# Will this change to a Trainium2 kernel pass its check?

The kernel runs 3 model parts in a row (internvit, dcn, santa) on the 8 cores of one Trainium2 chip. It is written with Tile and Bass and kept as a source tree under src/, which a build step joins into one file. The check builds it, runs it in the instruction-level simulator with the race detector on, and compares the outputs with a reference. The source before the change passes.

## The change

~~~diff
--- a/src/dcn/cross0.py
+++ b/src/dcn/cross0.py
@@ -1,7 +1,7 @@
 import concourse.bass as bass
 from src.dcn import config as cfg
 from src.dcn import weights
-from src.common.pe import accumulate
+from src.common.pe import accumulate, warm
 from src.common.types import ACT, ALU, BF16, P
 def product(k, f, bank, w, rhs, n):
     for m in range(2):
@@ -56,6 +56,7 @@
     pp = k.arena.pp
     with k.flows.section("dcn_first") as f:
         const = weights.columns(k, f, d, pp[0][:, 0, :].bitcast(BF16))
+        f.finish(f.pe.tick(warm(k, pp[1][:, 0, :], 36)), k.c.ones, pp[1])
         a = First(k, f, d, d.parts[0])
         a.cross(const)
         a.deep(const)
--- a/src/dcn/cross1.py
+++ b/src/dcn/cross1.py
@@ -2,7 +2,7 @@
 from src.dcn.cross0 import product, share
 from src.dcn.rows import turn_own
 from src.internvit.feed import down
-from src.internvit.mlp import share as vit_share
+from src.internvit.mlp import share_b
 from src.common.norm import statistics
 from src.common.pe import accumulate, turn
 from src.common.types import ACT, ALU, LOG_EXP, P
@@ -52,21 +52,21 @@
         out, _ = share(k, f, d.parts[1])
         out, shared = share(k, f, d.parts[2], *out)
         done = down(k, f, m, pp[3], None, range(8))
-        turned = turn_own(k, f, m.y0A, m.y0rA, pp[0][:, 0, :], *out)
         f.finish(done, m.hid, pp[3], k.stream.slot("down0"), k.stream.slot("down1"))
-        for o in (*out[2:], turned):
+        for o in out[2:]:
             f.finish(o, pp[0], pp[1])
         f.finish(a.read, d.cols2)
         f.finish(a.summed, pp[2], d.cols2)
         f.finish(a.kept, pp[2])
         f.finish(a.rows, k.c.identf)
-        f.finish(shared, k.stream.slot("d23"))
+        f.finish(shared, k.stream.slot("d23"), k.c.ident)
 def last_product(k, m):
     pp = k.arena.pp
     with k.flows.section("vit_last") as f:
         done = down(k, f, m, pp[3], None, range(8, 16))
         f.finish(done, m.hid, k.stream.slot("down2"), k.stream.slot("down3"))
-        vit_share(k, f, m, "B", pp[3], done, None)
+        share_b(k, f, m, pp[3], done)
+        f.finish(turn_own(k, f, m.y0A, m.y0rA, pp[0][:, 0, :]), pp[0])
 class PartB:
     def __init__(self, k, f, d, banks):
         self.d, self.b = d, Second(k, f, d, d.parts[1], *banks)
--- a/src/dcn/finish.py
+++ b/src/dcn/finish.py
@@ -34,8 +34,8 @@
     with k.flows.section("dcn_tokens") as f:
         bank = [pp[0][:, i, 0:P].bitcast(BF16).rearrange("p (m q) -> p m q", m=2) for i in range(2)]
         ready = normalize(k, f, d, p)
-        for b in range(2):
-            m, z = deep(k, f, d, p, b, pp[2][:, b, :], ready)
+        made = [deep(k, f, d, p, b, pp[2][:, b, :], ready) for b in range(2)]
+        for b, (m, z) in enumerate(made):
             f.pe.wait(m)
             t = f.pe.tick(turn(k, [bank[b][:, i, 0:96] for i in range(2)], blocks(p.y1[0:96, b, :], 2)))
             f.dve.wait(m)
--- a/src/internvit/half_b.py
+++ b/src/internvit/half_b.py
@@ -18,16 +18,16 @@
     with k.flows.section("vit_half_b") as f:
         xt, xb = prepare(k, f, v, m, pp[3][:, 1, :].bitcast(BF16).rearrange("p (k q) -> p k q", k=8))
         a = Half(k, f, v, m, "A", pp[0][:, 1, 0:128], f.dve)
-        bank = pp[0][:, 0, :].rearrange("p (k q) -> p k q", k=8)
+        banks = [pair[:, 0, 0:256].rearrange("p (k q) -> p k q", k=4) for pair in (pp[0], pp[3])]
         f.dve.wait(xb)
-        between = {2: [lambda: a.project(bank, range(0, 4))], 4: [lambda: a.project(bank, range(4, 8)), a.residual], 7: [a.mean]}
-        att.stage(f, 3, False, v.mixb, between)
+        half = lambda i: [lambda: a.project(banks[i], range(4 * i, 4 * i + 4)), lambda: a.residual(range(4 * i, 4 * i + 4))]
+        att.stage(f, 3, False, v.mixb, {2: half(0), 4: half(1), 7: [a.mean]})
         k.stream.issue(f, "d23", xt)
         a.center()
         att.invert(f, 3, 0)
         a.variance(lambda: att.invert(f, 3, 1))
         att.divide(f, 3, v.mixb)
-        f.pe.tick(warm(k, pp[3][:, 0, :], 60))
+        f.pe.tick(warm(k, pp[3][:, 0, :], 96))
         a.finish()
         a.carry()
         f.finish(att.mixfree[1], v.mixb, v.rc, pp[1])
--- a/src/internvit/mlp.py
+++ b/src/internvit/mlp.py
@@ -2,7 +2,7 @@
 from src.internvit import config as cfg
 from src.internvit.feed import Up, down
 from src.internvit.norm2 import Half
-from src.common.types import ALU, GELU, LOG_EXP, wide
+from src.common.types import ACT, ALU, GELU, LOG_EXP, wide
 def first(k, v, m, fold):
     nc, pp = k.nc, k.arena.pp
     k.pid = nc.vector.partition_id()
@@ -14,7 +14,7 @@
             up.part(g)
             up.gelu(g)
             if g == 0:
-                k.stream.issue(f, "sd0", up.done[0])
+                k.stream.issue(f, "su2", up.done[0])
             if g == 1:
                 o = b.project(pp[3][:, 0, :].rearrange("p (k q) -> p k q", k=8))
                 f.finish(o, v.gotB, k.stream.slot("wo0"), k.stream.slot("wo1"))
@@ -35,7 +35,7 @@
         f.finish(b.carried, m.rsB, m.cB, m.x2B, v.xb, m.db)
         f.finish(up.out[3], pp[0], pp[1])
         done = down(k, f, m, pp[2], up.out)
-        share(k, f, m, "A", pp[2], done, b.carried)
+        share_a(k, f, m, pp[2], done, b.carried)
         f.finish(done, m.hid, *(k.stream.slot(f"down{j}") for j in range(4)))
 def second_up(k, m, beside):
     pp = k.arena.pp
@@ -50,17 +50,31 @@
 def used_up(k, flag):
     with k.flows.section("vit_used_up") as f:
         f.finish(f.pool.tick(k.nc.gpsimd.memset(flag[:], 1.0)), flag)
-def share(k, f, m, h, pair, done, carried):
+def share_a(k, f, m, pair, done, carried):
     nc = k.nc
     out = pair[:].rearrange("p b (m q) -> p (b m) q", m=4)
     ls = wide(k.late.block(cfg.N + "ls_m", cfg.KB), cfg.OWN)
-    c, x2, s = (getattr(m, n + h) for n in ("c", "x2", "s"))
+    c, x2, s = m.cA, m.x2A, m.sA
     f.dve.wait(done, carried)
     f.finish(f.dve.tick(nc.vector.tensor_mul(s[:], out[:, :, 64:128], ls)), s)
     t = f.dve.tick(nc.vector.tensor_mul(c[:], out[:, :, 0:64], ls))
     f.dve.wait(t)
     o = f.dve.tick(nc.vector.tensor_add(c[:], c[:], x2[:]))
     f.finish(o, c, x2, pair, k.late.cols)
+def share_b(k, f, m, pair, done):
+    nc, dve, act = k.nc, [], []
+    for bank in (0, 1):
+        mine, his = slice(4 * bank, 4 * bank + 4), range(4 - 4 * bank, 8 - 4 * bank)
+        out = [pair[:, i, :].rearrange("p (m q) -> p m q", m=4) for i in (bank, 1 - bank)]
+        f.dve.wait(done, *act)
+        ls = wide(k.late.block(cfg.N + "ls_m", cfg.KB)[:, mine], cfg.OWN)
+        dve.append(f.dve.tick(nc.vector.tensor_mul(m.cB[:, mine, :], out[0][:, :, 0:64], ls)))
+        f.act.wait(done, *dve[:bank])
+        for i, j in enumerate(his):
+            ins = nc.scalar.activation(m.sB[:, j, :], out[1][:, i, 64:128], ACT.Identity, scale=k.late.col(cfg.N + "ls_m", j))
+        act.append(f.act.tick(ins))
+    f.finish(dve[1], m.cB, pair, k.late.cols)
+    f.finish(act[1], m.sB, pair, k.late.cols)
 def total_a(k, m):
     with k.flows.section("vit_total_A") as f:
         for p, q in PARTS.items():
@@ -70,6 +84,10 @@
         ins = f.dve.tick(k.nc.vector.tensor_tensor(m.y0A[:], m.cA[:], m.gA[:], ALU.add))
         f.finish(ins, m.y0A, m.cA, m.gA)
 def total_b(k, m):
+    add = k.nc.gpsimd.tensor_tensor
     with k.flows.section("vit_total_B") as f:
-        f.finish(f.pool.tick(k.nc.gpsimd.tensor_tensor(m.y0B[:], m.cB[:], m.gB[:], ALU.add)), m.cB, m.gB, m.y0B)
+        t = f.pool.tick(add(m.cB[:], m.cB[:], m.x2B[:], ALU.add))
+        f.finish(t, m.x2B)
+        f.pool.wait(t)
+        f.finish(f.pool.tick(add(m.y0B[:], m.cB[:], m.gB[:], ALU.add)), m.cB, m.gB, m.y0B)
 
--- a/src/internvit/norm2.py
+++ b/src/internvit/norm2.py
@@ -1,7 +1,7 @@
 from src.internvit import config as cfg
 from src.common.norm import center, column_sums, inverse_root
 from src.common.pe import accumulate
-from src.common.types import P, wide
+from src.common.types import ALU, P, wide
 class Half:
     def __init__(self, k, f, v, m, name, stats, helper):
         self.k, self.f, self.v, self.m, self.stats, self.helper = k, f, v, m, stats, helper
@@ -14,19 +14,20 @@
     def project(self, bank, blocks=range(cfg.KB)):
         f, k = self.f, self.k
         w = [k.stream.view("wo0"), k.stream.view("wo1")]
-        for m in blocks:
-            ins = accumulate(k, bank[:, m, :], ((w[j // 4][:, j % 4, m * P : (m + 1) * P], self.got[:, j, :]) for j in range(cfg.KB)))
+        for i, m in enumerate(blocks):
+            ins = accumulate(k, bank[:, i, :], ((w[j // 4][:, j % 4, m * P : (m + 1) * P], self.got[:, j, :]) for j in range(cfg.KB)))
         self.projected, self.bank = f.pe.tick(ins), bank
         return self.projected
-    def residual(self):
+    def residual(self, blocks=range(cfg.KB)):
         f, nc, v = self.f, self.k.nc, self.v
         f.dve.wait(self.projected)
-        m = f.dve.tick(nc.vector.tensor_mul(self.c[:], self.bank, self.wide("ls_a")))
-        f.dve.wait(m)
-        self.x2m = f.dve.tick(nc.vector.tensor_add(self.x2[:], self.c[:], v.xb[:, :, self.s]))
+        for i, m in enumerate(blocks):
+            ins = nc.vector.scalar_tensor_tensor(self.x2[:, m, :], self.bank[:, i, :], self.k.late.col(cfg.N + "ls_a", m), v.xb[:, m, self.s], ALU.mult, ALU.add)
+        self.x2m = f.dve.tick(ins)
         self.helper.wait(self.x2m)
         copy = nc.scalar.copy if self.helper is f.act else self.helper.eng.tensor_copy
-        self.xhm = self.helper.tick(copy(self.xh[:], self.x2[:]))
+        b = slice(blocks[0], blocks[-1] + 1)
+        self.xhm = self.helper.tick(copy(self.xh[:, b, :], self.x2[:, b, :]))
     def mean(self):
         self.summed = column_sums(self.k, self.f, self.stats[:, 0:64], self.xh, self.xhm)
     def center(self):
--- a/src/santa/up.py
+++ b/src/santa/up.py
@@ -39,6 +39,7 @@
             work()
     for j in range(12, 16):
         norm.block(j)
+    k.stream.ready(f.pe, "su3")
     out = []
     for bank in range(4):
         for m in (2 * bank, 2 * bank + 1):
~~~

## Review

The diff moves weight issues and tile releases across several sections. In src/internvit/mlp.py the stream name issued after group 0 changes from sd0 to su2, and b.carried, x2B and the sections that end them matter. How does the file stand before the change, and which sections hold the affected tiles?

~~~text
$ cat -n src/internvit/mlp.py | sed -n '1,78p'
1	from src.dcn.parts import COLUMNS as PARTS
2	from src.internvit import config as cfg
3	from src.internvit.feed import Up, down
4	from src.internvit.norm2 import Half
5	from src.common.types import ALU, GELU, LOG_EXP, wide
6	def first(k, v, m, fold):
7	    nc, pp = k.nc, k.arena.pp
8	    k.pid = nc.vector.partition_id()
9	    with k.flows.section("vit_mlp_a") as f:
10	        nc.scalar.preload_act_table_set(GELU)
11	        b = Half(k, f, v, m, "B", pp[3][:, 1, 0:128], f.dve)
12	        up = Up(k, f, m, "A")
13	        for g in range(4):
14	            up.part(g)
15	            up.gelu(g)
16	            if g == 0:
17	                k.stream.issue(f, "sd0", up.done[0])
18	            if g == 1:
19	                o = b.project(pp[3][:, 0, :].rearrange("p (k q) -> p k q", k=8))
20	                f.finish(o, v.gotB, k.stream.slot("wo0"), k.stream.slot("wo1"))
21	                b.residual()
22	            if g == 2:
23	                b.mean()
24	                b.center()
25	        nc.scalar.preload_act_table_set(LOG_EXP)
26	        b.variance()
27	        b.finish()
28	        b.carry()
29	        fold(f)
30	        nc.scalar.preload_act_table_set(GELU)
31	        f.finish(up.done[3], m.hA, *(k.stream.slot(f"up{j}") for j in range(4)))
32	        f.finish(b.rsm, pp[3], k.c.eps6)
33	        f.finish(b.sqm, m.xhB)
34	        f.finish(b.varied, m.xhB, m.sqB, m.rsB, k.c.ones)
35	        f.finish(b.carried, m.rsB, m.cB, m.x2B, v.xb, m.db)
36	        f.finish(up.out[3], pp[0], pp[1])
37	        done = down(k, f, m, pp[2], up.out)
38	        share(k, f, m, "A", pp[2], done, b.carried)
39	        f.finish(done, m.hid, *(k.stream.slot(f"down{j}") for j in range(4)))
40	def second_up(k, m, beside):
41	    pp = k.arena.pp
42	    with k.flows.section("vit_up_b") as f:
43	        beside(f)
44	        up = Up(k, f, m, "B")
45	        for g in range(4):
46	            up.part(g)
47	            up.gelu(g)
48	        f.finish(up.done[3], m.hB, *(k.stream.slot(f"up{j}") for j in range(4)))
49	        f.finish(up.out[3], m.hid, k.late.cols, pp[0], pp[1])
50	def used_up(k, flag):
51	    with k.flows.section("vit_used_up") as f:
52	        f.finish(f.pool.tick(k.nc.gpsimd.memset(flag[:], 1.0)), flag)
53	def share(k, f, m, h, pair, done, carried):
54	    nc = k.nc
55	    out = pair[:].rearrange("p b (m q) -> p (b m) q", m=4)
56	    ls = wide(k.late.block(cfg.N + "ls_m", cfg.KB), cfg.OWN)
57	    c, x2, s = (getattr(m, n + h) for n in ("c", "x2", "s"))
58	    f.dve.wait(done, carried)
59	    f.finish(f.dve.tick(nc.vector.tensor_mul(s[:], out[:, :, 64:128], ls)), s)
60	    t = f.dve.tick(nc.vector.tensor_mul(c[:], out[:, :, 0:64], ls))
61	    f.dve.wait(t)
62	    o = f.dve.tick(nc.vector.tensor_add(c[:], c[:], x2[:]))
63	    f.finish(o, c, x2, pair, k.late.cols)
64	def total_a(k, m):
65	    with k.flows.section("vit_total_A") as f:
66	        for p, q in PARTS.items():
67	            y = getattr(m, "y0A" + p)
68	            ins = f.dve.tick(k.nc.vector.tensor_tensor(y[:], m.cA[:, :, q], m.gA[:, :, q], ALU.add))
69	            f.finish(ins, y)
70	        ins = f.dve.tick(k.nc.vector.tensor_tensor(m.y0A[:], m.cA[:], m.gA[:], ALU.add))
71	        f.finish(ins, m.y0A, m.cA, m.gA)
72	def total_b(k, m):
73	    with k.flows.section("vit_total_B") as f:
74	        f.finish(f.pool.tick(k.nc.gpsimd.tensor_tensor(m.y0B[:], m.cB[:], m.gB[:], ALU.add)), m.cB, m.gB, m.y0B)
~~~

The old share reads x2B and ends it at line 63, and line 17 issues sd0. In the changed mlp.py su2 takes that place. From the diff's names issue, su2, su3, sd0, slot and ready: who issues, marks and consumes each stream piece across src/?

~~~text
$ grep -rnE 'stream\.(issue|ready|slot|view)|"(su|sd)[0-9]|su\{|sd\{|def (issue|ready|slot|view)' src
src/internvit/norm2.py:16:        w = [k.stream.view("wo0"), k.stream.view("wo1")]
src/internvit/feed.py:11:        w = [k.stream.view(f"up{g // 2 * 2 + i}") for i in range(2)]
src/internvit/feed.py:26:        w = k.stream.view(f"down{j // 4}")
src/internvit/mlp.py:17:                k.stream.issue(f, "sd0", up.done[0])
src/internvit/mlp.py:20:                f.finish(o, v.gotB, k.stream.slot("wo0"), k.stream.slot("wo1"))
src/internvit/mlp.py:31:        f.finish(up.done[3], m.hA, *(k.stream.slot(f"up{j}") for j in range(4)))
src/internvit/mlp.py:39:        f.finish(done, m.hid, *(k.stream.slot(f"down{j}") for j in range(4)))
src/internvit/mlp.py:48:        f.finish(up.done[3], m.hB, *(k.stream.slot(f"up{j}") for j in range(4)))
src/internvit/half_b.py:25:        k.stream.issue(f, "d23", xt)
src/internvit/half_b.py:35:        f.finish(a.projected, k.stream.slot("wo0"), k.stream.slot("wo1"))
src/internvit/enter.py:10:        k.stream.issue(f, "d1")
src/dcn/cross0.py:19:        m = product(k, f, self.z[0], k.stream.view("c0"), self.rhs, 8)
src/dcn/cross0.py:31:        m = product(k, f, self.z[1], k.stream.view("d1"), self.rhs, 8)
src/dcn/cross0.py:40:    nc, pp, w, out = k.nc, k.arena.pp, k.stream.view("d23", 0), []
src/dcn/cross0.py:68:        f.finish(z0, k.stream.slot("c0"))
src/dcn/cross0.py:69:        f.finish(z1, k.stream.slot("d1"))
src/dcn/cross0.py:74:        f.finish(shared, k.stream.slot("d23"), k.c.ident)
src/dcn/finish.py:14:    w3, out, r = k.stream.view("d23", 1), bank[0 : p.rows, 0:256], slice(0, p.rows)
src/dcn/finish.py:29:    f.finish(z, p.h2all, d.bn, d.bd3, k.c.ident, k.stream.slot("d23"))
src/dcn/finish.py:50:        f.finish(z, p.h2all, d.bn, d.bd3, k.stream.slot("d23"))
src/dcn/weights.py:6:        w = k.stream.view(key)
src/dcn/weights.py:7:        k.stream.ready(f.dve, key)
src/dcn/weights.py:9:        f.finish(m, k.stream.slot(key))
src/dcn/cross1.py:16:        z = product(k, f, self.z1, k.stream.view("c1"), lambda j: p.x1all[:, j // 2, j % 2, :], 16)
src/dcn/cross1.py:17:        f.finish(z, p.x1all, k.stream.slot("c1"))
src/dcn/cross1.py:56:        f.finish(done, m.hid, pp[3], k.stream.slot("down0"), k.stream.slot("down1"))
src/dcn/cross1.py:63:        f.finish(shared, k.stream.slot("d23"))
src/dcn/cross1.py:68:        f.finish(done, m.hid, k.stream.slot("down2"), k.stream.slot("down3"))
src/common/stream.py:11:    def slot(self, key):
src/common/stream.py:13:    def view(self, key, part=0):
src/common/stream.py:19:    def issue(self, flow, upto, credit=None):
src/common/stream.py:28:    def ready(self, lane, key):
src/santa/down.py:5:    w = [k.stream.view(f"sd{j}") for j in range(4)]
src/santa/config.py:7:    out = [(f"su{j}", [(rows("w_up")[:, 4 * j : 4 * j + 4, :], (4, 1024))]) for j in range(4)]
src/santa/config.py:8:    return out + [(f"sd{j}", [(rows("w_down")[:, 2 * j : 2 * j + 2, :], (2, 2048))]) for j in range(4)]
src/santa/mlp.py:11:        k.stream.issue(f, "sd3", rows)
src/santa/mlp.py:32:        f.end(s.h, k.c.identf, k.c.ident, *(k.stream.slot(f"su{j}") for j in range(4)), lanes=("pe",))
src/santa/mlp.py:40:        f.finish(z, s.hid, *(k.stream.slot(f"sd{j}") for j in range(4)))
src/santa/up.py:30:    w = [k.stream.view(f"su{j}") for j in range(4)]
~~~

The grep showed slot, view, issue and ready defined at src/common/stream.py lines 11 to 28, with sd0 issued at mlp.py line 17 and sd3 at src/santa/mlp.py line 11. How do issue and ready choose semaphores, counts, slots and queue order?

~~~text
$ cat -n src/common/stream.py | sed -n '1,60p'
1	class Stream:
2	    def __init__(self, tc, arena):
3	        self.arena = arena
4	        self.sems = [tc.alloc_semaphore(f"slot_{i}") for i in range(len(arena.ring))]
5	        self.keys, self.loads, self.slots, self.marks = [], {}, {}, {}
6	        self.next = 0
7	    def plan(self, loads, slots):
8	        for (key, parts), slot in zip(loads, slots, strict=True):
9	            self.keys.append(key)
10	            self.loads[key], self.slots[key] = parts, slot
11	    def slot(self, key):
12	        return self.arena.ring[self.slots[key]]
13	    def view(self, key, part=0):
14	        at = 0
15	        for i, (_, (a, b)) in enumerate(self.loads[key]):
16	            if i == part:
17	                return self.slot(key)[:, at : at + a * b].rearrange("p (a b) -> p a b", a=a)
18	            at += a * b
19	    def issue(self, flow, upto, credit=None):
20	        flow.sp.wait(credit)
21	        last = self.keys.index(upto)
22	        while self.next <= last:
23	            key = self.keys[self.next]
24	            for part, (src, _) in enumerate(self.loads[key]):
25	                self.marks[key] = flow.load(flow.sp, self.sems[self.slots[key]], self.view(key, part), src)
26	            flow.finish(self.marks[key], self.slot(key))
27	            self.next += 1
28	    def ready(self, lane, key):
29	        lane.wait(self.marks[key])
~~~

The order of pieces, their places in memory and the functions that the diff uses in flows and arena decide the hazards. Which lines in src/common define arena banks pp and tick?

~~~text
$ grep -rnE 'Stream\(|pieces|pp\b.*=|def (finish|end|tick|wait|section|warm|accumulate|turn|turn_own|column_sums)\b|vit_last|vit_total_B|total_b|last_product|x2B|arena\.[a-z_]+\(' src
src/internvit/norm2.py:42:    def finish(self):
src/internvit/feed.py:8:        self.banks = [k.arena.pp[g // 2][:, g % 2, :].rearrange("p (m q) -> p m q", m=4) for g in range(4)]
src/internvit/mlp.py:7:    nc, pp = k.nc, k.arena.pp
src/internvit/mlp.py:19:                o = b.project(pp[3][:, 0, :].rearrange("p (k q) -> p k q", k=8))
src/internvit/mlp.py:35:        f.finish(b.carried, m.rsB, m.cB, m.x2B, v.xb, m.db)
src/internvit/mlp.py:41:    pp = k.arena.pp
src/internvit/mlp.py:72:def total_b(k, m):
src/internvit/mlp.py:73:    with k.flows.section("vit_total_B") as f:
src/internvit/half_b.py:17:    pp = k.arena.pp
src/internvit/half_b.py:19:        xt, xb = prepare(k, f, v, m, pp[3][:, 1, :].bitcast(BF16).rearrange("p (k q) -> p k q", k=8))
src/internvit/half_b.py:21:        bank = pp[0][:, 0, :].rearrange("p (k q) -> p k q", k=8)
src/internvit/half_b.py:39:        f.end(pp[3], lanes=("pe",))
src/internvit/plan.py:49:    "x2B": ([8, 64], F32, 45056),
src/internvit/enter.py:8:    pp = k.arena.pp
src/internvit/enter.py:12:        vbank = [pp[2][:, i, :].rearrange("p (b c) -> p b c", b=4) for i in range(2)]
src/internvit/attend.py:74:            pieces = [(out[a, :].rearrange("p (n t) -> p t n", t=2), lambda ap: ap)]
src/internvit/attend.py:79:            pieces = [(cores[:, :, 0:24], by_core(1)), (cores[:, :, 24:48], by_core(0))]
src/internvit/attend.py:80:            pieces.append((cores[:, :, 48:64].rearrange("p s (q t) -> p s q t", t=2), rest))
src/internvit/attend.py:81:        for to, part in pieces:
src/internvit/ln1.py:37:    nc, c, pp = k.nc, k.c, k.arena.pp
src/internvit/ln1.py:83:        self.banks = [k.arena.pp[i][:].rearrange("p b (k q) -> p (b k) q", k=4) for i in (0, 3)]
src/schedule.py:14:    pp, tiles = k.arena.pp, arrivals(v, m, d, s)
src/schedule.py:57:    cross1.last_product(k, m)
src/schedule.py:60:    vmlp.total_b(k, m)
src/dcn/rows.py:2:def turn_own(k, f, y, rows, bank, *free):
src/dcn/cross0.py:40:    nc, pp, w, out = k.nc, k.arena.pp, k.stream.view("d23", 0), []
src/dcn/cross0.py:56:    pp = k.arena.pp
src/dcn/finish.py:33:    nc, pp, p = k.nc, k.arena.pp, d.parts[0]
src/dcn/finish.py:35:        bank = [pp[0][:, i, 0:P].bitcast(BF16).rearrange("p (m q) -> p m q", m=2) for i in range(2)]
src/dcn/finish.py:53:    pp = k.arena.pp
src/dcn/cross1.py:33:    def turn(self, *free):
src/dcn/cross1.py:45:    pp = k.arena.pp
src/dcn/cross1.py:64:def last_product(k, m):
src/dcn/cross1.py:65:    pp = k.arena.pp
src/dcn/cross1.py:66:    with k.flows.section("vit_last") as f:
src/dcn/cross1.py:81:    pp = k.arena.pp
src/common/params.py:15:    def turn(self, f, loaded, psum):
src/common/norm.py:19:def column_sums(k, f, out, x, ready):
src/common/arena.py:22:        self.pp = [nc.alloc_psum_tensor(f"pp{i}", [P, 2, 512], F32) for i in range(4)]
src/common/flow.py:7:    def tick(self, ins):
(53 lines in all)
~~~

stream.py lines 4 to 29 showed one semaphore per ring slot, marks per key taken at issue, and the credit wait on flow.sp. plan.py line 49 places x2B at 45056. Which tiles share x2B, cB, sB and y0B addresses?

~~~text
$ cat -n src/internvit/plan.py | sed -n '1,80p'
1	from src.common.types import BF16, F32
2	ENTER = {
3	    "xnT": ([8, 1024], BF16, 0),
4	    **{f"xs{i}": ([2, 1024], BF16, 16384 + 4096 * i) for i in range(4)},
5	    "rsb": ([2, 512], F32, 32768),
6	    "xl": ([1024], BF16, 36864),
7	    "pT": ([4, 512], BF16, 81920),
8	    "rc": ([512], F32, 86016),
9	    "wraw": ([3, 8, 128], BF16, 38912),
10	    "ws": ([3, 8, 128], BF16, 45056),
11	    "qa": ([2, 1024], BF16, 51200),
12	    "ka": ([2, 1024], BF16, 55296),
13	    "va": ([2, 8, 128], BF16, 59392),
14	    "srall": ([8, 128], BF16, 63488),
15	    "mixa": ([512], BF16, 63488),
16	    "mixb": ([512], BF16, 64512),
17	    "gotA": ([8, 64], BF16, 65536),
18	    "gotB": ([8, 64], BF16, 66560),
19	    "xo": ([1024], BF16, 67584),
20	    "xb": ([8, 128], F32, 69632),
21	    "lift": ([384], BF16, 69632),
22	    "head": ([384], BF16, 70400),
23	    "tail": ([384], F32, 71168),
24	    "sr": ([128], BF16, 72704),
25	    "bsel": ([8, 9], BF16, 72960),
26	    "rscol": ([8], F32, 73120),
27	    "lnv": ([1], F32, 73152),
28	    "t9": ([3, 3], BF16, 73184),
29	    "pk1": ([128], BF16, 73984),
30	    "gain": ([8], F32, 74496),
31	    "gb": ([2, 8], BF16, 74592),
32	    "cols1": ([64], F32, 74656),
33	    "cols1b": ([64], BF16, 74912),
34	    "brow": ([3, 128], BF16, 75168),
35	    "st6": ([2, 6], F32, 76000),
36	    "mr": ([3], F32, 76064),
37	    "mneg": ([2, 4, 72], BF16, 76512),
38	}
39	MLP = {
40	    "hA": ([2, 8, 64], BF16, 79872),
41	    "xhA": ([8, 64], BF16, 49152),
42	    "xhB": ([8, 64], BF16, 82944),
43	    "sqA": ([8, 64], BF16, 50176),
44	    "sqB": ([8, 64], BF16, 84992),
45	    "rsA": ([64], F32, 73728),
46	    "rsB": ([64], F32, 86272),
47	    "x2A": ([8, 64], F32, 40960),
48	    "cA": ([8, 64], F32, 43008),
49	    "x2B": ([8, 64], F32, 45056),
50	    "cB": ([8, 64], F32, 47104),
51	    "sA": ([8, 64], BF16, 49152),
52	    "sB": ([8, 64], BF16, 50176),
53	    "hid": ([16, 128], BF16, 51200),
54	    "y0AA": ([8, 24], BF16, 59392),
55	    "y0AB": ([8, 24], BF16, 59776),
56	    "y0AC": ([8, 16], BF16, 60160),
57	    "y0A": ([8, 64], BF16, 60416),
58	    "y0rA": ([512], BF16, 59392),
59	    "y0B": ([8, 64], BF16, 60416),
60	    "y0rB": ([512], BF16, 61440),
61	    "hB": ([2, 8, 64], BF16, 67584),
62	    "ob": ([8], F32, 77664),
63	    "db": ([8], F32, 77696),
64	    "gA": ([8, 64], BF16, 77824),
65	    "gB": ([8, 64], BF16, 78848),
66	}
~~~

The grep named src/schedule.py lines 57 and 60 for last_product and total_b. What section order runs, and which sections lie between vit_last and vit_total_B?

~~~text
$ cat -n src/schedule.py | sed -n '1,80p'
1	import concourse.bass as bass
2	from src.common.types import P
3	from src.dcn import cross0, cross1, finish, weights
4	from src.internvit import enter, half_b, ln1
5	from src.internvit import mlp as vmlp
6	from src.internvit.attend import Attend
7	from src.outputs import store
8	from src.santa import config as santa
9	from src.santa import mlp as smlp
10	from src.santa.down import reduce
11	from src.setup import arrivals, setup
12	def run(k):
13	    v, m, d, s = setup(k)
14	    pp, tiles = k.arena.pp, arrivals(v, m, d, s)
15	    att = Attend(k, v, (pp[0], pp[3]), [pp[2][:, i, :] for i in range(2)], [pp[1][:, i, :] for i in range(2)])
16	    ln1.padding(k, v)
17	    with k.x.line(len(tiles), [t[:] for t in tiles]) as line:
18	        internvit(k, line, v, m, d, s, att)
19	        dcn(k, line, m, d, s)
20	        tokens(k, line, m, d, s)
21	def internvit(k, line, v, m, d, s, att):
22	    ln1.statistics(k, v)
23	    line.gather(v.srall[0 : ln1.ROWS], v.sr[0 : ln1.ROWS], "R p c -> S p R c")
24	    enter.run(k, v, att)
25	    enter.to_owners(line, v.mixa, v.gotA)
26	    half_b.run(k, v, m, att)
27	    enter.to_owners(line, v.mixb, v.gotB)
28	    line.to_sibling(m.hA[:, 1], m.hA[:, 0])
29	    vmlp.first(k, v, m, lambda f: weights.fold(k, f))
30	    line.to_sibling(m.hB[:, 1], m.hB[:, 0])
31	    line.to_sibling(m.gA[:], m.sA[:])
32	    vmlp.second_up(k, m, lambda f: small_loads(k, f, d, s))
33	    vmlp.total_a(k, m)
34	    for p in d.parts:
35	        line.gather(p.yT, getattr(m, "y0A" + p.name), "R p j q -> S p R j q")
36	    vmlp.used_up(k, d.flag)
37	    line.meet(d.flags, d.flag)
38	def dcn(k, line, m, d, s):
39	    a, b, c = d.parts
40	    x1 = lambda p: line.gather(p.x1all, p.x1h, "R p m c -> S p R m c")
41	    d2 = lambda p: line.swap(p.d2got, p.d2p, "R p s c -> s p R c")
42	    st = lambda p: line.gather(p.stall[0 : p.rows], p.st[0 : p.rows], "R p b c -> S p R b c")
43	    h2 = lambda p: line.gather(p.h2all, p.h2, "R p c -> S p R c")
44	    cross0.run(k, d)
45	    for send in (x1, d2):
46	        send(a)
47	    for p in (b, c):
48	        x1(p)
49	    cross1.run_a(k, d, m)
50	    for send in (h2, st):
51	        send(a)
52	    for p in (b, c):
53	        d2(p)
54	    finish.run_a(k, d, s)
55	    line.gather(s.st3all[0 : a.rows], d.st3[0 : a.rows], "R p b c -> S p R b c")
56	    line.gather(s.yall, d.y1T, "R p m t -> S p R m t")
57	    cross1.last_product(k, m)
58	    line.to_sibling(m.gB[:], m.sB[:])
59	    line.to_first(rows(s, a), own_rows(s, m, "A"))
60	    vmlp.total_b(k, m)
61	def small_loads(k, f, d, s):
62	    b_down = k.ins[santa.N + "b_down"]
63	    own = [(s.bd[:, P * i : P * i + P], b_down[bass.ds(k.spid * P + 1024 * i, P)]) for i in range(2)]
64	    f.finish(weights.load_rows(k, f, d, *own), s.bd)
65	def rows(s, p):
66	    every = s.every1[p.name]
67	    return lambda r: every[0 : p.rows, r], p.y1[0 : p.rows], every
68	def own_rows(s, m, half):
69	    every = s.every0[half]
70	    return lambda r: every[:, r], getattr(m, "y0r" + half)[:], every
71	def tokens(k, line, m, d, s):
72	    a, b, c = d.parts
73	    smlp.run_up(k, s, d, m)
74	    line.to_first(own_rows(s, m, "B"))
75	    for what in ("1A", "0A", "0B"):
76	        store(k, s, what)
77	    line.gather(b.h2all, b.h2, "R p c -> S p R c")
78	    line.gather(b.stall[0 : b.rows], b.st[0 : b.rows], "R p b c -> S p R b c")
79	    cross1.run_c(k, d)
80	    line.gather(c.h2all, c.h2, "R p c -> S p R c")
~~~

The grep pointed at src/common/flow.py line 7 for tick and the diff calls f.finish and f.pe.tick with new tiles. How do finish, end and the section hold and release a tile and its lanes?

~~~text
$ cat -n src/common/flow.py | sed -n '1,80p'
1	from contextlib import contextmanager
2	ENGINES = ("pe", "act", "dve", "pool", "sp")
3	SETS = 3
4	class Lane:
5	    def __init__(self, eng, sem, section):
6	        self.eng, self.sem, self.section, self.n, self.seen = eng, sem, section, 0, {}
7	    def tick(self, ins):
8	        ins.then_inc(self.sem, 1)
9	        self.n += 1
10	        return (self.sem, self.n, self.section)
11	    def wait(self, *marks):
12	        for mark in marks:
13	            if mark is not None and mark[2] == self.section and self.seen.get(id(mark[0]), 0) < mark[1]:
14	                self.seen[id(mark[0])] = mark[1]
15	                self.eng.wait_ge(mark[0], mark[1])
16	class Flow:
17	    def __init__(self, done, lanes, section):
18	        self.done, self.lanes, self.section, self.loads = done, lanes, section, {}
19	        for name, lane in lanes.items():
20	            setattr(self, name, lane)
21	    def load(self, lane, sem, out, in_):
22	        lane.eng.dma_start(out=out, in_=in_).then_inc(sem, 16)
23	        self.loads[sem] = self.loads.get(sem, 0) + 16
24	        return (sem, self.loads[sem], self.section)
25	    def finish(self, mark, *tensors):
26	        self.done.setdefault(mark[:2], []).extend(t[:] for t in tensors)
27	    def end(self, *tensors, lanes=ENGINES):
28	        for name in lanes:
29	            if self.lanes[name].n:
30	                self.finish((self.lanes[name].sem, self.lanes[name].n), *tensors)
31	class Flows:
32	    def __init__(self, tc):
33	        nc = tc.nc
34	        self.tc, self.count = tc, 0
35	        self.engines = dict(pe=nc.tensor, act=nc.scalar, dve=nc.vector, pool=nc.gpsimd, sp=nc.sync)
36	        self.sems = [{e: tc.alloc_semaphore(f"{e}{i}") for e in ENGINES} for i in range(SETS)]
37	    @contextmanager
38	    def section(self, name):
39	        sems = self.sems[self.count % SETS]
40	        self.count += 1
41	        done = {}
42	        flow = Flow(done, {e: Lane(self.engines[e], sems[e], self.count) for e in ENGINES}, self.count)
43	        with self.tc.tile_critical(name=name, done=done):
44	            yield flow
45	            for lane in flow.lanes.values():
46	                if lane.n:
47	                    done.setdefault((lane.sem, lane.n), [])
48	            for sem, n in flow.loads.items():
49	                done.setdefault((sem, n), [])
~~~

plan.py and schedule.py gave the MLP tile offsets and section order; flow.py line 13 drops marks of other sections. Open hazards: the su3 load against its readers, x2B living until vit_total_B, turn_own beside y0B, bank shares in half_b and cross0, both deep passes. Where are slots planned, and who else lies around 45056?

~~~text
$ grep -rnE '\.plan\(|stream\.|ring|slots|, 4[4-7][0-9]{3}\)|def turn_own|turn\(k, |def warm|turned|free\)|y0rA|y0A\b' src
src/internvit/norm2.py:16:        w = [k.stream.view("wo0"), k.stream.view("wo1")]
src/internvit/feed.py:11:        w = [k.stream.view(f"up{g // 2 * 2 + i}") for i in range(2)]
src/internvit/feed.py:26:        w = k.stream.view(f"down{j // 4}")
src/internvit/mlp.py:17:                k.stream.issue(f, "sd0", up.done[0])
src/internvit/mlp.py:20:                f.finish(o, v.gotB, k.stream.slot("wo0"), k.stream.slot("wo1"))
src/internvit/mlp.py:31:        f.finish(up.done[3], m.hA, *(k.stream.slot(f"up{j}") for j in range(4)))
src/internvit/mlp.py:39:        f.finish(done, m.hid, *(k.stream.slot(f"down{j}") for j in range(4)))
src/internvit/mlp.py:48:        f.finish(up.done[3], m.hB, *(k.stream.slot(f"up{j}") for j in range(4)))
src/internvit/mlp.py:67:            y = getattr(m, "y0A" + p)
src/internvit/mlp.py:70:        ins = f.dve.tick(k.nc.vector.tensor_tensor(m.y0A[:], m.cA[:], m.gA[:], ALU.add))
src/internvit/mlp.py:71:        f.finish(ins, m.y0A, m.cA, m.gA)
src/internvit/half_b.py:8:    t = f.pe.tick(turn(k, [psum[:, j, :] for j in range(cfg.KB)], blocks(v.xo[:], cfg.KB)))
src/internvit/half_b.py:25:        k.stream.issue(f, "d23", xt)
src/internvit/half_b.py:35:        f.finish(a.projected, k.stream.slot("wo0"), k.stream.slot("wo1"))
src/internvit/plan.py:10:    "ws": ([3, 8, 128], BF16, 45056),
src/internvit/plan.py:49:    "x2B": ([8, 64], F32, 45056),
src/internvit/plan.py:50:    "cB": ([8, 64], F32, 47104),
src/internvit/plan.py:57:    "y0A": ([8, 64], BF16, 60416),
src/internvit/plan.py:58:    "y0rA": ([512], BF16, 59392),
src/internvit/enter.py:10:        k.stream.issue(f, "d1")
src/internvit/enter.py:34:        turned = k.late.turn(f, turn.out[7], pp[3][:, 1, :].bitcast(BF16))
src/internvit/enter.py:39:        att.max_unit(f, 0, 1, [turned])
src/internvit/enter.py:68:        f.finish(turned, v.cols1, v.cols1b)
src/internvit/ln1.py:84:        self.turned, self.out = {}, {}
src/internvit/ln1.py:94:        self.turned[b] = f.pe.tick(ins)
src/internvit/ln1.py:96:        lane.wait(self.turned[b])
src/internvit/ln1.py:99:            f.finish(self.turned[b], v.xs[i])
src/schedule.py:35:        line.gather(p.yT, getattr(m, "y0A" + p.name), "R p j q -> S p R j q")
src/dcn/rows.py:2:def turn_own(k, f, y, rows, bank, *free):
src/dcn/rows.py:4:    f.pe.wait(*free)
src/dcn/cross0.py:19:        m = product(k, f, self.z[0], k.stream.view("c0"), self.rhs, 8)
src/dcn/cross0.py:31:        m = product(k, f, self.z[1], k.stream.view("d1"), self.rhs, 8)
src/dcn/cross0.py:40:    nc, pp, w, out = k.nc, k.arena.pp, k.stream.view("d23", 0), []
src/dcn/cross0.py:68:        f.finish(z0, k.stream.slot("c0"))
src/dcn/cross0.py:69:        f.finish(z1, k.stream.slot("d1"))
src/dcn/cross0.py:74:        f.finish(shared, k.stream.slot("d23"), k.c.ident)
src/dcn/plan.py:10:    **parts("h1", lambda n, b: [2, 8 * n], BF16, 67584, 68352, 44544),
src/dcn/plan.py:38:    **parts("h2", lambda n, b: [8 * n], BF16, 43520, 43904, 44288),
src/dcn/finish.py:13:def deep(k, f, d, p, b, bank, ready, *free):
src/dcn/finish.py:14:    w3, out, r = k.stream.view("d23", 1), bank[0 : p.rows, 0:256], slice(0, p.rows)
(91 lines in all)
~~~

The output was cut at 40 of 91 lines: it named h1 of src/dcn/plan.py at 44544 and no line that plans the slots. x2B spans 45056 to 47104 and su3 is now late. Which attend.py lines use the pairs pp[0], pp[3]?

~~~text
$ grep -rnE 'bank|pair|def |between|wait\(|accumulate|matmul|free' src/internvit/attend.py
7:    def __init__(self, k, v, maxbufs, scorebanks, mixbanks):
8:        self.k, self.v, self.maxbufs, self.scorebanks, self.mixbanks = k, v, maxbufs, scorebanks, mixbanks
9:        self.units, self.free = 0, [None, None]
12:        self.row, self.mixfree, self.rcfree = {}, [None, None], None
13:    def max_unit(self, f, s, qb, after=()):
18:        f.pe.wait(self.free[u], *after)
20:            ins = nc.tensor.matmul(buf[:, j, :], v.qa[:, h, q : q + P], v.ka[:, h, 512 * j : 512 * j + 512], start=True, stop=True)
22:        f.dve.wait(m)
23:        self.free[u] = f.dve.tick(nc.vector.tensor_reduce(v.mneg[:, s % 2, qb, 64:65], buf[:], AX.XY, ALU.max, negate=True))
25:    def projected(self, f):
27:    def max_row(self, f, s):
32:        f.pe.wait(self.free[u], self.free[1 - u])
34:            ins = nc.tensor.matmul(buf[0:72, qb * P : (qb + 1) * P], v.mneg[:, s % 2, qb, :], self.k.c.ident[:], start=True, stop=True)
36:        f.dve.wait(m)
37:        self.free[u] = self.row[s] = f.dve.tick(nc.vector.tensor_copy(v.qa[64:65, h, half * cfg.HALF : (half + 1) * cfg.HALF], buf[64:65, 0:512]))
39:    def score(self, f, s, kb):
43:        f.pe.wait(self.row[s], self.exps.get(n - 2))
44:        bank = self.scorebanks[n % 2]
45:        m = f.pe.tick(nc.tensor.matmul(bank, v.ka[:, h, kb * P : (kb + 1) * P], v.qa[:, h, half * cfg.HALF : (half + 1) * cfg.HALF], start=True, stop=True))
46:        f.act.wait(m, self.read.get(n - RING))
47:        self.exps[n] = f.act.tick(nc.scalar.activation(v.pT[:, n % RING, :], bank, ACT.Exp))
49:    def mix(self, f, s, kb):
53:        f.pe.wait(self.exps[n], self.mixfree[s % 2] if kb == 0 else None)
54:        self.read[n] = f.pe.tick(nc.tensor.matmul(self.mixbanks[s % 2], v.va[:, h, kb, :], v.pT[:, n % RING, :], start=kb == 0, stop=kb == 7))
55:    def invert(self, f, s, step):
61:            f.act.wait(self.summed[s])
62:            self.log = f.act.tick(nc.scalar.activation(rc, self.mixbanks[s % 2][z, :], ACT.Ln))
64:            f.act.wait(self.log)
66:    def divide(self, f, s, out):
70:        f.dve.wait(self.inverse, self.summed[s])
72:        mix, rc = halves(self.mixbanks[s % 2][a, :]), halves(v.rc[a, :])
83:        self.mixfree[s % 2] = f.dve.tick(ins)
84:    def stage(self, f, s, ahead, before=None, between=None):
96:            for work in (between or {}).get(kb, ()):
~~~

attend.py lines 13 to 34 use the first pair list for max units and max rows, while score and mix use other banks. Whether stage 3 calls max units was not shown. The diff lengthens x2B and y0A: which other planned tiles have offsets in their byte ranges, and where are stream slots planned?

~~~text
$ grep -rnE '(F32|BF16|F8|FP8)[A-Z0-9]*, .*\b(4[4-6][0-9]{3}|5[7-9][0-9]{3}|6[01][0-9]{3})\b|\.plan\(|SLOTS|issue\(f, "sd3"|credit=|def run_up|, rows\)|ready\(' src
src/internvit/plan.py:10:    "ws": ([3, 8, 128], BF16, 45056),
src/internvit/plan.py:13:    "va": ([2, 8, 128], BF16, 59392),
src/internvit/plan.py:49:    "x2B": ([8, 64], F32, 45056),
src/internvit/plan.py:54:    "y0AA": ([8, 24], BF16, 59392),
src/internvit/plan.py:55:    "y0AB": ([8, 24], BF16, 59776),
src/internvit/plan.py:56:    "y0AC": ([8, 16], BF16, 60160),
src/internvit/plan.py:57:    "y0A": ([8, 64], BF16, 60416),
src/internvit/plan.py:58:    "y0rA": ([512], BF16, 59392),
src/internvit/plan.py:59:    "y0B": ([8, 64], BF16, 60416),
src/internvit/plan.py:60:    "y0rB": ([512], BF16, 61440),
src/dcn/rows.py:12:    f.finish(m, rows)
src/dcn/plan.py:8:    **parts("x1", lambda n, b: [2, 8 * n], F32, 57344, 63488, 62464),
src/dcn/plan.py:10:    **parts("h1", lambda n, b: [2, 8 * n], BF16, 67584, 68352, 44544),
src/dcn/plan.py:38:    **parts("h2", lambda n, b: [8 * n], BF16, 43520, 43904, 44288),
src/dcn/weights.py:7:        k.stream.ready(f.dve, key)
src/common/arena.py:4:SLOTS, SLOT_BYTES = 15, 8192
src/common/arena.py:6:LATE_SLOTS, LATE_AT = 4, 8192
src/common/arena.py:8:CONST_AT = RING_AT + SLOTS * SLOT_BYTES
src/common/arena.py:20:        self.ring = [self._at(f"ring{i}", [SLOT_BYTES // 2], BF16, RING_AT + i * SLOT_BYTES) for i in range(SLOTS)]
src/common/arena.py:21:        self.ring += [self._at(f"ring{SLOTS + i}", [SLOT_BYTES // 2], BF16, WORK_AT + LATE_AT + i * SLOT_BYTES) for i in range(LATE_SLOTS)]
src/common/stream.py:19:    def issue(self, flow, upto, credit=None):
src/common/stream.py:28:    def ready(self, lane, key):
src/setup.py:11:SLOTS = [*range(19), 0, 1, 9]
src/setup.py:17:    k.stream.plan(vit.loads(ins) + dcn.loads(ins) + santa.loads(ins), SLOTS)
src/setup.py:22:    more += [(s, over(f"santa_{n}", places, n)) for n, places in splan.OVER_SLOTS.items()]
src/santa/mlp.py:6:def run_up(k, s, d, vm):
src/santa/mlp.py:11:        k.stream.issue(f, "sd3", rows)
src/santa/plan.py:5:    "y2a0": ([128], BF16, 57344),
src/santa/plan.py:6:    "y2a1": ([128], BF16, 57600),
src/santa/plan.py:7:    "y2b0": ([128], BF16, 57856),
src/santa/plan.py:8:    "y2b1": ([128], BF16, 58112),
src/santa/plan.py:23:OVER_SLOTS = {
src/santa/up.py:17:    def __init__(self, k, f, s, spread, rows):
~~~

src/setup.py line 11 lists 22 slots ending 0, 1, 9, and arena.py line 21 lays late slots in work memory. In the printed offsets no santa or dcn tile starts inside x2B. The issue up to sd3 now also loads su3: what credit precedes it, and where does up.py read its weights?

~~~text
$ grep -rnE 'issue|rows( |\)|,)?.*=|pe\.(wait|tick)|w\[|for .*range|norm\.|work|accumulate|section|up\.|OVER|ring|spread' src/santa
src/santa/down.py:1:from src.common.pe import accumulate, warm
src/santa/down.py:5:    w = [k.stream.view(f"sd{j}") for j in range(4)]
src/santa/down.py:6:    for n in range(16):
src/santa/down.py:9:        f.pe.wait(free.get(n - 4))
src/santa/down.py:10:        z = f.pe.tick(accumulate(k, bank, ((w[j // 2][:, j % 2, m * P : (m + 1) * P], s.hid[:, j, :]) for j in range(8))))
src/santa/down.py:20:    with k.flows.section(f"santa_reduce{i}") as f:
src/santa/down.py:22:            f.finish(f.pe.tick(warm(k, pp[2][:, 0, :], 24)), pp[2], k.c.ones)
src/santa/down.py:25:            shares = [got[:, r, t] for r in range(8)] + [s.res[:, i, t]]
src/santa/down.py:26:            z = f.pe.tick(accumulate(k, o, ((x, k.c.ident[:]) for x in shares)))
src/santa/config.py:6:    rows = lambda n: ins[N + n].rearrange("(k p) c -> p k c", p=128)
src/santa/config.py:7:    out = [(f"su{j}", [(rows("w_up")[:, 4 * j : 4 * j + 4, :], (4, 1024))]) for j in range(4)]
src/santa/config.py:8:    return out + [(f"sd{j}", [(rows("w_down")[:, 2 * j : 2 * j + 2, :], (2, 2048))]) for j in range(4)]
src/santa/mlp.py:5:from src.santa.up import Norm, spread, up
src/santa/mlp.py:8:    with k.flows.section("santa_up") as f:
src/santa/mlp.py:10:        rows = spread(k, f, s, pp[2], part.product)
src/santa/mlp.py:11:        k.stream.issue(f, "sd3", rows)
src/santa/mlp.py:13:        banks = [pp[i // 2][:, i % 2, :].rearrange("p (m q) -> p m q", m=2) for i in range(4)]
src/santa/mlp.py:18:        f.sp.wait(norm.h[4])
src/santa/mlp.py:24:        for i in range(2):
src/santa/mlp.py:29:        f.finish(norm.last, pp[2], s.mv, s.st3all)
src/santa/mlp.py:30:        f.finish(norm.h[15], s.tt, s.rs, k.c.eps5)
src/santa/mlp.py:32:        f.end(s.h, k.c.identf, k.c.ident, *(k.stream.slot(f"su{j}") for j in range(4)), lanes=("pe",))
src/santa/mlp.py:35:    with k.flows.section("santa_down") as f:
src/santa/mlp.py:36:        banks = [pp[2 + i // 2][:, i % 2, :] for i in range(4)]
src/santa/mlp.py:40:        f.finish(z, s.hid, *(k.stream.slot(f"sd{j}") for j in range(4)))
src/santa/plan.py:11:OVER_Y = {"every0A": ([8, 512], BF16, 0)}
src/santa/plan.py:12:OVER_UP = {
src/santa/plan.py:23:OVER_SLOTS = {
src/santa/plan.py:28:    12: {f"every2{h}{i}": ([8, 128], BF16, 2048 * (2 * "ab".index(h) + i)) for h in "ab" for i in range(2)},
src/santa/up.py:4:def spread(k, f, s, bank, beside):
src/santa/up.py:6:    m = aggregate(k, f, [s.mv[0:96, b, :] for b in range(2)], [s.st3all[0:96, :, b, :] for b in range(2)])
src/santa/up.py:10:    f.pe.wait(m, r)
src/santa/up.py:11:    for i in range(2):
src/santa/up.py:12:        for b in range(2):
src/santa/up.py:15:    return f.pe.tick(ins)
src/santa/up.py:17:    def __init__(self, k, f, s, spread, rows):
src/santa/up.py:18:        self.k, self.f, self.s, self.spread, self.rows, self.h = k, f, s, spread, rows, {}
src/santa/up.py:22:        f.dve.wait(self.spread, self.h.get(j - 4))
src/santa/up.py:30:    w = [k.stream.view(f"su{j}") for j in range(4)]
src/santa/up.py:32:        return nc.tensor.matmul(banks[m // 2][:, m % 2, 0:192], w[j // 4][:, j % 4, m * P : (m + 1) * P], s.h[:, j, :], start=j == 0 and m % 2 == 0, stop=j == 15, skip_group_check=True)
(52 lines in all)
~~~

santa/mlp.py lines 10 and 11 take the credit from spread's mark, and up.py line 32 indexes w by j // 4; its loop was not shown, the body of spread only in part. In src/dcn/finish.py the diff makes both deep calls before the DVE waits for m: does deep share any tile between passes?

~~~text
$ cat -n src/dcn/finish.py | sed -n '1,62p'
1	from src.common.norm import aggregate, inverse_root
2	from src.common.pe import accumulate, blocks, turn
3	from src.common.types import ALU, BF16, P
4	def normalize(k, f, d, p):
5	    nc, r = k.nc, slice(0, p.rows)
6	    xp, mv, rs = p.xp[r], p.mv[r], p.rs[r]
7	    m = aggregate(k, f, [mv[:, b, :] for b in range(p.blocks)], [p.stall[r, :, b, :] for b in range(p.blocks)])
8	    root = inverse_root(k, f, rs, mv[:, :, 1], k.c.eps5[r], m)
9	    f.dve.wait(m)
10	    for b in range(p.blocks):
11	        ins = nc.vector.scalar_tensor_tensor(xp[:, b, :], xp[:, b, :], mv[:, b, 0:1], d.gn[r], ALU.subtract, ALU.mult)
12	    return f.dve.tick(ins), root
13	def deep(k, f, d, p, b, bank, ready, *free):
14	    w3, out, r = k.stream.view("d23", 1), bank[0 : p.rows, 0:256], slice(0, p.rows)
15	    f.pe.wait(*free)
16	    biases = [(k.c.ident[:, r], t[:]) for t in (d.bn, d.bd3)]
17	    z = f.pe.tick(accumulate(k, out, biases + [(p.h2all[:, j, p.block(b)], w3[:, j, :]) for j in range(8)]))
18	    f.dve.wait(z, *ready)
19	    return f.dve.tick(k.nc.vector.scalar_tensor_tensor(p.y1[r, b, :], p.xp[r, b, :], p.rs[r, b : b + 1], out, ALU.mult, ALU.add)), z
20	def keep(k, f, p, every, made):
21	    f.dve.wait(made)
22	    m = f.dve.tick(k.nc.vector.tensor_copy(every[0 : p.rows, 0], p.y1[0 : p.rows]))
23	    f.finish(m, every, p.y1)
24	def rows(k, f, d, p, banks, every):
25	    ready = normalize(k, f, d, p)
26	    for b in range(p.blocks):
27	        m, z = deep(k, f, d, p, b, banks[b], ready)
28	    f.finish(m, p.xp, p.stall, p.mv, p.rs, d.gn, p.y1)
29	    f.finish(z, p.h2all, d.bn, d.bd3, k.c.ident, k.stream.slot("d23"))
30	    keep(k, f, p, every, m)
31	    return m
32	def run_a(k, d, s):
33	    nc, pp, p = k.nc, k.arena.pp, d.parts[0]
34	    with k.flows.section("dcn_tokens") as f:
35	        bank = [pp[0][:, i, 0:P].bitcast(BF16).rearrange("p (m q) -> p m q", m=2) for i in range(2)]
36	        ready = normalize(k, f, d, p)
37	        for b in range(2):
38	            m, z = deep(k, f, d, p, b, pp[2][:, b, :], ready)
39	            f.pe.wait(m)
40	            t = f.pe.tick(turn(k, [bank[b][:, i, 0:96] for i in range(2)], blocks(p.y1[0:96, b, :], 2)))
41	            f.dve.wait(m)
42	            sm = f.dve.tick(nc.vector.bn_stats(d.st3[0:96, b, :], p.y1[0:96, b, :]))
43	            f.act.wait(t)
44	            ym = f.act.tick(nc.scalar.copy(d.y1T[:, :, p.block(b)], bank[b][:, :, 0:96]))
45	        f.finish(sm, d.st3)
46	        f.finish(ym, d.y1T, pp[0])
47	        f.finish(m, pp[2], p.xp, p.stall, p.mv, p.rs, d.gn, k.c.eps5)
48	        f.finish(sm, p.y1)
49	        f.finish(t, p.y1, k.c.ident)
50	        f.finish(z, p.h2all, d.bn, d.bd3, k.stream.slot("d23"))
51	        keep(k, f, p, s.every1["A"], m)
52	def run_bc(k, d, s):
53	    pp = k.arena.pp
54	    with k.flows.section("dcn_rows") as f:
55	        c = rows(k, f, d, d.parts[2], [pp[3][:, 0, :]], s.every1["C"])
56	        b = rows(k, f, d, d.parts[1], [pp[2][:, i, :] for i in range(2)], s.every1["B"])
57	        f.finish(b, pp[2])
58	        f.finish(c, pp[3], k.c.eps5)
~~~

finish.py lines 13 to 19 and 38 answered: the two deep passes read shared weights but write separate PSUM banks and separate y1[r, b]. The printed lines show no firing hazard; the up.py loop, rows.py, norm2's carry and the bases of the OVER tiles stay unread. Does the changed kernel pass the check?

## Verdict

1. dcn_tokens issues both deep passes first. finish.py 13-19 and 38 give each its own half of pp[2] and its own y1 block; turns and statistics still wait for their marks. That hazard is closed.
2. half_b splits project between pp[0] and pp[3], bank 0 each; arena.py 22 allots two 512-word banks per pair. The mean on PE waits for xhm of the second residual, later than both DVE reads, and precedes the warm write. attend.py 39-54 uses other banks for score and mix; that stage 3 calls no max unit is likely, not read.
3. share_b gives DVE and ACT opposite banks and swaps them after mutual waits on earlier marks; no cycle. Blocks 4*bank and 4-4*bank match the slices.
4. x2B (45056 to 47104) now lives until total_b, where the second Pool add waits for the first. h1 of part C ends at 44544+512=45056 if its n is 16. Bases of the OVER tiles were not read: open, likely harmless.
5. y0A is turned in vit_last, before to_first and total_b in schedule.py 57-60. rows.py was seen only in part: open, likely sound.
6. su3 and sd0 load in santa_up (setup.py 11, slots 17 and 18), after spread's PE mark. ready orders PE after su3, same section. The risk that weighs most is a read of w[3] before it; up.py 32 reads it for j from 12, and the diff puts ready after norm blocks 12-15. The earlier loop is unread, likely j below 12.
7. The cross0 warm precedes First on PE; likely harmless. Outcome: passes.

Forecast: passes.

## The check

~~~text
tile_stack_internvit_dcn_santa.py: 37 modules, 1642 lines
Relative error of output 0 in the simulator: 2.665e-03
Relative error of output 1 in the simulator: 4.486e-03
Relative error of output 2 in the simulator: 5.110e-03
1 passed
~~~

## What the pass rests on

The check printed 1 passed, with relative errors up to 5.110e-03; it did not show why. The loop around the new ready for su3 in src/santa/up.py was left unread. In which matmuls is the su3 view read, and does any other line there put PE behind its load?

~~~text
$ cat -n src/santa/up.py | sed -n '1,60p'
1	from src.santa import config as cfg
2	from src.common.norm import aggregate, inverse_root
3	from src.common.types import ACT, ALU, GELU, P
4	def spread(k, f, s, bank, beside):
5	    nc, c = k.nc, k.c
6	    m = aggregate(k, f, [s.mv[0:96, b, :] for b in range(2)], [s.st3all[0:96, :, b, :] for b in range(2)])
7	    r = inverse_root(k, f, s.rs[0:96], s.mv[0:96, :, 1], c.eps5[0:96], m)
8	    nc.scalar.preload_act_table_set(GELU)
9	    beside()
10	    f.pe.wait(m, r)
11	    for i in range(2):
12	        for b in range(2):
13	            col = s.mv[0:96, b, 0:1] if i == 0 else s.rs[0:96, b : b + 1]
14	            ins = nc.tensor.matmul(bank[:, i, 96 * b : 96 * b + 96], col.broadcast_to([96, P]), c.identf[0:96, 0:96], start=b == 0, stop=b == 1, skip_group_check=True)
15	    return f.pe.tick(ins)
16	class Norm:
17	    def __init__(self, k, f, s, spread, rows):
18	        self.k, self.f, self.s, self.spread, self.rows, self.h = k, f, s, spread, rows, {}
19	    def block(self, j):
20	        k, f, s, nc = self.k, self.f, self.s, self.k.nc
21	        t = s.tt[:, j % 4, :]
22	        f.dve.wait(self.spread, self.h.get(j - 4))
23	        m = f.dve.tick(nc.vector.tensor_tensor(t, s.yall[:, j // 2, j % 2, :], self.rows[:, 0, 0:192], ALU.subtract))
24	        f.dve.wait(m)
25	        m = self.last = f.dve.tick(nc.vector.tensor_tensor(t, t, self.rows[:, 1, 0:192], ALU.mult))
26	        f.act.wait(m)
27	        self.h[j] = f.act.tick(nc.scalar.activation(s.h[:, j, :], t, ACT.Identity, bias=k.tail.col(cfg.N + "b_m", j), scale=k.tail.col(cfg.N + "g_m", j)))
28	def up(k, f, s, norm, banks, between):
29	    nc = k.nc
30	    w = [k.stream.view(f"su{j}") for j in range(4)]
31	    def mul(m, j):
32	        return nc.tensor.matmul(banks[m // 2][:, m % 2, 0:192], w[j // 4][:, j % 4, m * P : (m + 1) * P], s.h[:, j, :], start=j == 0 and m % 2 == 0, stop=j == 15, skip_group_check=True)
33	    for j in range(12):
34	        norm.block(j)
35	        f.pe.wait(norm.h[j])
36	        for m in range(8):
37	            mul(m, j)
38	        for work in between.get(j, ()):
39	            work()
40	    for j in range(12, 16):
41	        norm.block(j)
42	    k.stream.ready(f.pe, "su3")
43	    out = []
44	    for bank in range(4):
45	        for m in (2 * bank, 2 * bank + 1):
46	            for j in range(12, 16):
47	                f.pe.wait(norm.h[j])
48	                ins = mul(m, j)
49	        f.act.wait(f.pe.tick(ins))
50	        for m in (2 * bank, 2 * bank + 1):
51	            out.append(f.act.tick(nc.scalar.activation(s.hid[:, m, :], banks[bank][:, m % 2, 0:192], ACT.Gelu_apprx_tanh, bias=k.tail.col(cfg.N + "b_up", m))))
52	    return out
~~~

up.py lines 40 to 49 answered: su3 is read for j 12 to 15, after line 42, and the other PE waits there are on norm.h marks from ACT, which do not follow the load. Without line 42, how does the check report the reads of ring slot 17?

The change loads su3 in santa_up itself, so PE's wait at line 42 of src/santa/up.py is what orders the DMA into ring slot 17 before the matmuls at line 48 read w[3]. The waits on norm.h cover ACT's writes of s.h, and the spread mark orders the start of the load after PE, not its end before PE. Without line 42 nothing orders the load's write with the reads: a data race, which the race detector should report as RaceCondition, unless the check of read bytes stops the run first.

~~~diff
--- a/src/santa/up.py
+++ b/src/santa/up.py
@@ -39,7 +39,6 @@
             work()
     for j in range(12, 16):
         norm.block(j)
-    k.stream.ready(f.pe, "su3")
     out = []
     for bank in range(4):
         for m in (2 * bank, 2 * bank + 1):
~~~

The build should pass; the run should fail in santa_up with a RaceCondition between the SP queue's DMA write of ring slot 17 and a PE matmul that reads su3.

~~~text
tile_stack_internvit_dcn_santa.py: 37 modules, 1641 lines
E   concourse.bass_interp.WorkerRaceCondition: Worker process crashed during simulation: 1 (exit code 1), 2 (exit code 1), 3 (exit code 1), 4 (exit code 1), 5 (exit code 1), 6 (exit code 1), 7 (exit code 1), 8 (exit code 1)
E   Worker 1 raised bass_rust.RaceCondition: Single-core race (core 0)
E   READ(timed_kernel/ring17_111) without proper synchronization with prior op WRITE(timed_kernel/ring17_111) that updates slot_17 to 16, but this READ only waited on slot_17 >= 0. The prior op is SDMA packets on HWDGE queue of SP (qSPDynamicHW) engines 0,1,2,3,4,5,6,7,8,9,10,11,12,13,14,15 (#42 on engine 0).
E   Prior Instruction I-3309 :  SP DMACopy wait:S[x2]>=16 out=[dt.bfloat16@timed_kernel/ring17_111_set:[[4096, 128], [1024, 4], [1, 1024]]] in=[dt.bfloat16@santa_w_up_set+1572864:[[1024, 128], [131072, 4], [1, 1024]]] queue=qSPDynamicHW mode=Copy oob_is_err=True cce_op=AluOpType.bypass single_packet=False ant_dge_precooked=True  update:S[slot_17]+=16 layer=timed_kernel
E   Current Instruction I-3547 :  PE Matmult wait:S[act2]>=32 out=[dt.float32@pp0_set:[[1024, 128], [1, 192]]] in=[dt.bfloat16@timed_kernel/santa_8_h_294_set+2304:[[3072, 128], [1, 192]], dt.bfloat16@timed_kernel/ring17_111_set:[[4096, 128], [1, 128]]] start_tensor_calc=False stop_tensor_calc=False tile_size=(128, 128) tile_position=(0, 0)  layer=timed_kernel
E   Prior WRITE AP: PhysicalAccessPattern(ap=[[4096, 128], [1024, 4], [1, 1024]], offset=0, dtype=dt.bfloat16, dynamic_ap_info=None, memref='timed_kernel/ring17_111', memsetref='timed_kernel/ring17_111_set', shape_register=None, bass_ap=None)
E   Current READ AP: PhysicalAccessPattern(ap=[[4096, 128], [1, 128]], offset=0, dtype=dt.bfloat16, dynamic_ap_info=None, memref='timed_kernel/ring17_111', memsetref='timed_kernel/ring17_111_set', shape_register=None, bass_ap=None)
E   Shadow view of prior WRITE:1574
E   Shadow view of current READ:1701
E   Prior Instruction Traceback:
E     File "test_sim_stack_internvit_dcn_santa.py", line 1161, in test_tile_stack_internvit_dcn_santa
E       _rtest()
E     File "test_sim_stack_internvit_dcn_santa.py", line 867, in test_tile_stack_internvit_dcn_santa
E       _ret = tile_stack_internvit_dcn_santa_kernel(tc, ins, outs)
E     File "src/main.py:23, in tile_stack_internvit_dcn_santa_kernel
E       schedule__run(k)
E     File "src/schedule.py:20, in schedule__run
E       schedule__tokens(k, line, m, d, s)
E     File "src/schedule.py:73, in schedule__tokens
E       santa_mlp__run_up(k, s, d, m)
E     File "src/santa/mlp.py:11, in santa_mlp__run_up
E       k.stream.issue(f, "sd3", rows)
E     File "src/common/stream.py:25, in issue
E       self.marks[key] = flow.load(flow.sp, self.sems[self.slots[key]], self.view(key, part), src)
E     File "src/common/flow.py:22, in load
E       lane.eng.dma_start(out=out, in_=in_).then_inc(sem, 16)
E   Current Instruction Traceback:
E     File "test_sim_stack_internvit_dcn_santa.py", line 1161, in test_tile_stack_internvit_dcn_santa
E       _rtest()
E     File "test_sim_stack_internvit_dcn_santa.py", line 867, in test_tile_stack_internvit_dcn_santa
E       _ret = tile_stack_internvit_dcn_santa_kernel(tc, ins, outs)
E     File "src/main.py:23, in tile_stack_internvit_dcn_santa_kernel
E       schedule__run(k)
E     File "src/schedule.py:20, in schedule__run
E       schedule__tokens(k, line, m, d, s)
E     File "src/schedule.py:73, in schedule__tokens
E       santa_mlp__run_up(k, s, d, m)
E     File "src/santa/mlp.py:17, in santa_mlp__run_up
E       hid = santa_up__up(k, f, s, norm, banks, between)
E     File "src/santa/up.py:47, in santa_up__up
...
E     File "src/santa/up.py:32, in mul
E       return nc.tensor.matmul(banks[m // 2][:, m % 2, 0:192], w[j // 4][:, j % 4, m * common_types__P : (m + 1) * common_types__P], s.h[:, j, :], start=j == 0 and m % 2 == 0, stop=j == 15, skip_group_check=True)
E   caused by RuntimeError: in instruction I-3547: OpDebugInfo(OpDebugInfoData { op_name: None, tensorizer_id: None, filename: Some("tile_stack_internvit_dcn_santa.py"), lineno: Some(1461), bass_funcname: Some("santa_up__up.<locals>.mul"), kernel_name: Some("test_tile_stack_internvit_dcn_santa:timed_kernel"), 
E   (The other workers' errors are in this exception's `raised`, and on stderr.)
1 failed
~~~

## Why

The change ends the issue in src/internvit/mlp.py at su2, so su3 is loaded by the issue up to sd3 at src/santa/mlp.py line 11, inside santa_up. The ready call at line 42 of src/santa/up.py makes PE wait for that load's mark before the matmuls for j 12 to 15 read su3. The changed kernel passed; with line 42 removed, worker 1 raised a RaceCondition: a PE read of ring17 waited on slot_17 >= 0, while the SP DMA write updates it to 16. The runs do not isolate the other edits, such as x2B's longer use or share_b. Here the PE reads of su3 held with the load in the earlier section vit_mlp_a and no such wait, held with load and PE wait both in santa_up, and failed with that load but without that wait.

Read before the verdict: src/internvit/mlp.py:1-78, src/common/stream.py:1-60, src/internvit/plan.py:1-80, src/schedule.py:1-80, src/common/flow.py:1-80, src/dcn/finish.py:1-62.
